# Will this change to a Trainium2 kernel pass its check?

The kernel runs 3 model parts in a row (aimv2, helium, llama1b) on the 8 cores of one Trainium2 chip. It is written with Tile and Bass and kept as a source tree under src/, which a build step joins into one file. The check builds it, runs it in the instruction-level simulator with the race detector on, and compares the outputs with a reference. The source before the change passes.

## The change

~~~diff
--- a/src/common/stream.py
+++ b/src/common/stream.py
@@ -3,17 +3,21 @@
     def __init__(self, tc):
         self.tc, self.nc = tc, tc.nc
         self.ring = [tc.alloc_semaphore(f"load{i}") for i in range(RING)]
+        self.total = [0] * RING
         self.next = 0
-    def load(self, name, loads, queue="sync", after=()):
+    def load(self, name, loads, queue="sync", after=(), window=0):
         done, count, engine = {}, {}, getattr(self.nc, queue)
         with self.tc.tile_critical(name=name, done=done):
             if after:
                 engine.keepalive_nop([engine.lower_ap(t[:]) for t in after])
                 done[self.ring[self.next % RING], 16] = [t[:] for t in after]
             for tensor, dst, src in loads:
-                i = self.next % RING
+                i, behind = self.next % RING, (self.next - window) % RING
+                if window:
+                    engine.wait_ge(self.ring[behind], count.get(behind, self.total[behind]))
                 self.next += 1
                 count[i] = count.get(i, 0) + 16
+                self.total[i] += 16
                 engine.dma_start(dst, src).then_inc(self.ring[i], 16)
                 done.setdefault((self.ring[i], count[i]), []).append(tensor[:])
 
--- a/src/helium/loads.py
+++ b/src/helium/loads.py
@@ -1,16 +1,19 @@
 from src.common.types import P
 from src.helium.config import HEADS
+WINDOW = 3
 def load_front(k, b, half, after):
     ins, loads = k.ins, []
     w, first = ((b.wqkv, 0), (b.wtwin, 1024))[half]
     for c, n, name in ((0, HEADS * P, "helium_w_q"), (HEADS * P, P, "helium_w_k"), (HEADS * P + P, P, "helium_w_v")):
         src = ins[name][first : first + 1024, :].rearrange("(k p) c -> p k c", p=P)
-        loads.append((w, w[:, :, c : c + n], src))
+        step = 4 if n > P else 8
+        loads += [(w, w[:, i : i + step, c : c + n], src[:, i : i + step, :]) for i in range(0, 8, step)]
     if half:
         for raw, name in ((b.cosn, "helium_cos"), (b.sinn, "helium_sin")):
             loads.append((raw, raw[:], ins[name][:, :].rearrange("(t p) c -> p t c", p=P)))
-    k.stream.load("load_helium", loads, after=after)
+    k.stream.load("load_helium", loads, after=after, window=WINDOW if after else 0)
 def load_back(k, b, after):
     src = k.ins["helium_w_o"][:, :].rearrange("(k p) c -> p k c", p=P)
-    k.stream.load("load_helium_o", [(b.wo, b.wo[:, i : i + 8, :], src[:, i : i + 8, :]) for i in (0, 8)], after=after)
+    k.stream.load("load_helium_o", [(b.wo, b.wo[:, i : i + 4, :], src[:, i : i + 4, :]) for i in range(0, 16, 4)],
+                  after=after, window=WINDOW)
 
--- a/src/helium/qkv.py
+++ b/src/helium/qkv.py
@@ -5,19 +5,24 @@
 N = HEADS + 1
 def heads(ap):
     return ap[:, 0 : N * P].rearrange("p (h c) -> p h c", h=N)
-def products(k, a, b, t):
+def products(k, a, b, t, part):
     nc, number = k.nc, RAW[t % 2]
     received, z = z_tile(a, t)
     raw = k.bank[number]
-    k.take(k.pe, number)
-    k.pe.wait(*(b.at.get(("added", j)) for j in range(KT)))
-    for h in range(N):
+    if part == 0:
+        k.take(k.pe, number)
+        k.pe.wait(*(b.at.get(("added", j)) for j in range(KT)))
+    for h in (range(HEADS), range(HEADS, N))[part]:
         inst = matmul.accumulate(nc, raw[:, h * P : (h + 1) * P], [(b.wqkv[:, j, h * P : (h + 1) * P], z[:, j, :]) for j in range(KT)])
-    b.at["valued", t] = n = k.pe.add(matmul.accumulate(nc, raw[:, N * P :], [(z[:, j, :], b.wqkv[:, j, N * P :]) for j in range(KT)]))
+    if part:
+        inst = matmul.accumulate(nc, raw[:, N * P :], [(z[:, j, :], b.wqkv[:, j, N * P :]) for j in range(KT)])
+    b.at["multiplied", t] = k.pe.add(inst)
     k.pe.over(received, b.wqkv, raw)
+def rounded(k, b, t):
+    raw = k.bank[RAW[t % 2]]
     k.take(k.act, ("qkb", t % 2))
-    k.act.wait(n)
-    b.at["rounded", t] = k.act.add(nc.scalar.copy(b.qkb[t % 2][:], raw[:, 0 : N * P]))
+    k.act.wait(b.at["multiplied", t])
+    b.at["rounded", t] = k.act.add(k.nc.scalar.copy(b.qkb[t % 2][:], raw[:, 0 : N * P]))
     k.act.over(raw, b.qkb[t % 2])
 def swap(k, b, t):
     number = SWAPPED[t % 2]
@@ -28,7 +33,7 @@
     k.pe.over(b.qkb[t % 2], k.bank[number])
 def values(k, b, t):
     raw = k.bank[RAW[t % 2]]
-    k.act.wait(b.at["valued", t], b.at["rooted", t])
+    k.act.wait(b.at["multiplied", t], b.at["rooted", t])
     b.at["scaled", t] = k.act.add(k.nc.scalar.activation(b.v[:, t, :], raw[:, N * P :], ACT.Copy, scale=b.r[t][:]))
     k.act.over(raw, b.v, b.r[t])
 def rotate(k, b, t):
--- a/src/llama1b/loads.py
+++ b/src/llama1b/loads.py
@@ -1,19 +1,25 @@
 from src.common.types import P
 from src.llama1b.config import FIRST, HEAD, HEADS, KT, SEQS
+WINDOW = 3
 def load_cache(k, c, which, after):
     tensor, name = {"k": (c.kc, "llama1b_k_past"), "v": (c.vc, "llama1b_v_past")}[which]
     src = k.ins[name][:, 0, :, :].rearrange("b (p t) e -> p b t e", p=P)
-    k.stream.load("load_cache", [(tensor, tensor[:, b : b + 4], src[:, b : b + 4]) for b in range(0, SEQS, 4)], after=after)
+    k.stream.load("load_cache", [(tensor, tensor[:, b : b + 4], src[:, b : b + 4]) for b in range(0, SEQS, 4)],
+                  after=after, window=WINDOW)
 def load_front(k, c, after):
     ins, loads = k.ins, []
     for first, n, name in ((0, HEADS * HEAD, "q"), (HEADS * HEAD, HEAD, "k"), ((HEADS + 1) * HEAD, HEAD, "v")):
         src = ins[f"llama1b_w_{name}"][:, :].rearrange("(k p) c -> p k c", p=P)
-        for w, tiles in ((c.wqkv[0], slice(0, FIRST)), (c.wqkv[1], slice(FIRST, KT))):
-            loads.append((w, w[:, :, first : first + n], src[:, tiles, :]))
+        for w, at, end in ((c.wqkv[0], 0, FIRST), (c.wqkv[1], FIRST, KT)):
+            step = 5 if n > HEAD else KT
+            for i in range(at, end, step):
+                tiles = slice(i, min(i + step, end))
+                loads.append((w, w[:, tiles.start - at : tiles.stop - at, first : first + n], src[:, tiles, :]))
     for raw, name in ((c.cosn, "cos"), (c.sinn, "sin")):
         loads.append((raw, raw[:], ins[f"llama1b_{name}"][0:1, :].to_broadcast([SEQS, 32])))
-    k.stream.load("load_llama1b", loads, after=after)
+    k.stream.load("load_llama1b", loads, after=after, window=WINDOW)
 def load_back(k, c, after):
     src = k.ins["llama1b_w_o"][:, :].rearrange("(k p) c -> p k c", p=P)
-    k.stream.load("load_llama1b_o", [(c.wo, c.wo[:, i : i + 8, :], src[:, i : i + 8, :]) for i in (0, 8)], after=after)
+    k.stream.load("load_llama1b_o", [(c.wo, c.wo[:, i : i + 4, :], src[:, i : i + 4, :]) for i in range(0, 16, 4)],
+                  after=after, window=WINDOW)
 
--- a/src/schedule.py
+++ b/src/schedule.py
@@ -65,6 +65,8 @@
         CUT,
         (consts.rest,),
         CUT,
+        (gains.turn, 7, 2),
+        CUT,
     ]
 def aimv2(k, a, b, c):
     t1, t2, t3, t0 = 1, 2, 3, 0
@@ -77,18 +79,19 @@
         on_dve(t1), (m, a, t1), (m_send, a, t1), (w, a, t2), (warm, 6, 1), on_act(t2), (e, a, t0), (m, a, t2), (m_send, a, t2),
         (w, a, t3), (warm, 5, 2), on_dve(t3), (m, a, t3), (m_send, a, t3), (w, a, t0), (warm, 6, 1), on_act(t0),
         (o, a, t1), (o_send, a, t1), (m, a, t0), (m_send, a, t0), (warm, 4, 1), (o, a, t2), (o_send, a, t2),
-        (warm, 4, 4), (sq, a, t1, k.dve), (u, a, t1, 0), (u, a, t1, 1), (sums, a, t1), (sq, a, t2, k.dve), (roots, a, t1),
-        (o, a, t3), (o_send, a, t3), (o, a, t0), (o_send, a, t0), (act, a, t1),
-        (h_loads.load_front, b, 1, [a.x1s[t0]]), (h_loads.load_back, b, []),
-        (u, a, t2, 0), (sums, a, t2), (roots, a, t2), (turn, a, t1), (u, a, t2, 1), (act, a, t2), (sq, a, t3, k.act), (down, a, t1), (a_down.send, a, t1),
-        (u, a, t3, 0), (sums, a, t3), (roots, a, t3), (turn, a, t2), (u, a, t3, 1), (act, a, t3), (sq, a, t0, k.act), (down, a, t2), (a_down.send, a, t2),
-        CUT, (gains.turn, 1, 2), CUT,
+        (h_loads.load_front, b, 1, [a.x1s[t2]]),
+        (o, a, t3), (o_send, a, t3), (warm, 4, 4),
+        (sq, a, t1, k.dve), (u, a, t1, 0), (o, a, t0), (o_send, a, t0), (u, a, t1, 1), (sums, a, t1),
+        (sq, a, t2, k.dve), (roots, a, t1), (act, a, t1), (h_loads.load_back, b, []),
+        (u, a, t2, 0), (sums, a, t2), (roots, a, t2), (turn, a, t1), (u, a, t2, 1), (act, a, t2), (down, a, t1), (a_down.send, a, t1),
+        (sq, a, t3, k.dve), (h_weights.add_up, b, range(2)),
+        (u, a, t3, 0), (sums, a, t3), (roots, a, t3), (turn, a, t2), (u, a, t3, 1), (act, a, t3), (down, a, t2), (a_down.send, a, t2),
+        (h_weights.add_up, b, range(2, 4)),
         (a_fold.run, a, t1), (a_fold.send, a, t1), (a_fold.rows, a, t1),
-        (l_loads.load_cache, c, "k", [a.ys[t1]]),
+        (h_weights.add_up, b, range(4, 8)), (l_loads.load_cache, c, "k", [a.ys[t1]]),
         (turn, a, t3), (down, a, t3), (a_down.send, a, t3),
-        (h_weights.add_up, b, range(4)),
+        (sq, a, t0, k.act), (h_weights.angles, b),
         (a_fold.run, a, t2), (a_fold.send, a, t2), (a_fold.rows, a, t2),
-        (h_weights.add_up, b, range(4, 8)), (h_weights.angles, b),
         (l_loads.load_front, c, [a.ys[t2]]),
     ]
 def helium(k, a, b, c):
@@ -98,31 +101,31 @@
         return [(h_qkv.swap, b, t), (h_norm.tables, b, t), (h_qkv.values, b, t), (h_qkv.rotate, b, t), (h_project.own_columns, a, b, t)]
     def mix(t):
         return [(h_att.mix, b, t, 0), (h_att.mix, b, t, 1), (h_att.send, b, t)]
-    def norm(t):
-        return [(h_norm.squares, a, b, t), (h_norm.sums, b, t), (h_norm.roots, b, t)]
-    scores, weights, mixed = h_att.scores, h_att.weights, h_att.mix
+    def front(t):
+        return [(h_norm.squares, a, b, t), (h_qkv.products, a, b, t, 0), (h_norm.sums, b, t), (h_norm.roots, b, t),
+                (h_qkv.products, a, b, t, 1), (h_qkv.rounded, b, t)]
+    scores, weights = h_att.scores, h_att.weights
     keys = l_cache.steps(k, c)
     return [
-        (h_qkv.products, a, b, 0), *norm(0),
-        (sums, a, t0), (roots, a, t0), (u, a, t0, 0), *rotate(0), (u, a, t0, 1), (act, a, t0),
-        (a_fold.run, a, t3), (a_fold.send, a, t3),
-        (l_loads.load_cache, c, "v", [b.qkT]), (l_loads.load_back, c, []),
-        (scores, b, 0, 0), (scores, b, 0, 1), (weights, b, 0, 0), (weights, b, 0, 1), (turn, a, t0), *mix(0),
-        (a_fold.rows, a, t3), (down, a, t0), (a_down.send, a, t0),
-        (h_qkv.products, a, b, 1), *norm(1),
+        *front(0), *rotate(0),
+        (sums, a, t0), (roots, a, t0), (u, a, t0, 0), (scores, b, 0, 0), (scores, b, 0, 1), (weights, b, 0, 0), (weights, b, 0, 1),
+        *mix(0), (u, a, t0, 1), (act, a, t0),
+        (a_fold.run, a, t3), (a_fold.send, a, t3), (a_fold.rows, a, t3),
+        (l_loads.load_cache, c, "v", [b.mixs[0]]), (l_loads.load_back, c, []),
+        *front(1), (turn, a, t0), (down, a, t0), (a_down.send, a, t0),
         (h_project.run, b, 0), (l_enter.pick, b, c), (l_enter.send, c),
-        (l_qkv.tables, c), *rotate(1), *keys[:2],
+        *rotate(1), *keys[:2], (scores, b, 1, 0), (scores, b, 1, 1), (warm, 3, 2),
         (l_enter.gain, c), (l_enter.sums, c), (l_enter.roots, c), (l_qkv.products, c),
-        (scores, b, 1, 0), (scores, b, 1, 1), (weights, b, 1, 0), (l_qkv.rotate, c), *keys[2:],
-        (l_scores.spread, c), (weights, b, 1, 1), (l_scores.scores, c), *mix(1),
-        (h_qkv.products, a, b, 2), (l_scores.weights, c), *norm(2), (l_mix.turn, c), (l_mix.values, c), (l_mix.lift, c), (l_mix.send, c),
-        *rotate(2),
+        (weights, b, 1, 0), (weights, b, 1, 1), (l_qkv.tables, c), (l_qkv.rotate, c), *mix(1), *keys[2:],
+        (l_scores.spread, c), (l_scores.scores, c),
+        *front(2), (l_scores.weights, c), *rotate(2), (l_mix.turn, c), (l_mix.values, c), (l_mix.lift, c), (l_mix.send, c),
+        (scores, b, 2, 0), (scores, b, 2, 1), (weights, b, 2, 0), (weights, b, 2, 1), *mix(2),
         (h_project.run, b, 1), (h_project.send_all, b, 1),
-        (scores, b, 2, 0), (scores, b, 2, 1), (weights, b, 2, 0), (weights, b, 2, 1),
-        (l_project.run, b, c), (l_project.send, c), *mix(2),
-        (a_fold.run, a, t0), (a_fold.rows, a, t0), (a_fold.send_rows, a, 1, 2, 3, 0), (h_project.send, b, 0),
+        (l_project.run, b, c), (l_project.send, c),
+        (a_fold.run, a, t0), (a_fold.rows, a, t0),
         (h_project.run, b, 2), (h_project.send_all, b, 2),
+        (a_fold.send_rows, a, 1, 2, 3, 0), (h_project.send, b, 0),
+        (l_project.store, c), (h_project.store_all, b, 1), (h_project.store_all, b, 2),
         (a_fold.store, a, 1, 2, 3, 0), (h_project.store, b, 0),
-        (l_project.store, c), (h_project.store_all, b, 1), (h_project.store_all, b, 2),
     ]
 
~~~

## Review

The diff reorders src/schedule.py heavily, splits h_qkv.products and moves l_qkv.tables behind weights. Which order of steps does the unchanged schedule give around the aimv2 and helium lists?

~~~text
$ cat -n src/schedule.py | sed -n '1,80p'
1	from contextlib import ExitStack
2	from src.aimv2 import attention as a_att
3	from src.aimv2 import fold as a_fold
4	from src.aimv2 import loads as a_loads
5	from src.aimv2 import mlp_down as a_down
6	from src.aimv2 import mlp_up as a_up
7	from src.aimv2 import norm as a_norm
8	from src.aimv2 import plan as a_plan
9	from src.aimv2 import project as a_project
10	from src.aimv2 import qkv as a_qkv
11	from src.common import arena, consts, exchange, gains
12	from src.common.core import Core
13	from src.common.play import CUT, play
14	from src.common.warm import warm
15	from src.helium import attention as h_att
16	from src.helium import loads as h_loads
17	from src.helium import norm as h_norm
18	from src.helium import plan as h_plan
19	from src.helium import project as h_project
20	from src.helium import qkv as h_qkv
21	from src.helium import weights as h_weights
22	from src.llama1b import cache as l_cache
23	from src.llama1b import enter as l_enter
24	from src.llama1b import loads as l_loads
25	from src.llama1b import mix as l_mix
26	from src.llama1b import plan as l_plan
27	from src.llama1b import project as l_project
28	from src.llama1b import qkv as l_qkv
29	from src.llama1b import scores as l_scores
30	def run(tc, ins, outs):
31	    with ExitStack() as stack:
32	        k = Core(tc, ins, outs, stack)
33	        k.pid = k.nc.gpsimd.partition_id()
34	        a = a_plan.Plan(k.arena)
35	        b = h_plan.Plan(k.arena, a.receive_end)
36	        c = l_plan.Plan(k.arena, b.work_end, b.receive_end)
37	        k.gains = gains.Gains(k.arena, k.consts.end, arena.CONSTS_END)
38	        k.own_slot = (k.nc.vector.partition_id() % 4) * 2
39	        with exchange.opened(tc, a.received + b.received + c.received, 32) as k.exchange, tc.manual_schedule():
40	            play(k, "enter", enter(k, a, b))
41	            play(k, "aimv2", aimv2(k, a, b, c))
42	            play(k, "helium", helium(k, a, b, c))
43	def enter(k, a, b):
44	    act, dve = k.act, k.dve
45	    return [
46	        (a_loads.load_entry, a),
47	        (consts.first,),
48	        CUT,
49	        (warm, 7, 16),
50	        (a_norm.squares, a, 0, act), (a_norm.squares, a, 1, dve), (a_norm.squares, a, 2, act), (a_norm.squares, a, 3, act),
51	        (a_norm.roots, a, 0, (0,)), (a_norm.scale, a, 0),
52	        (a_norm.turn, a, 0), (a_norm.copy, a, 0, dve), (warm, 7, 1), (a_norm.turn, a, 1), (a_norm.copy, a, 1, act),
53	        CUT,
54	        (warm, 7, 2), (gains.turn, 7, 1),
55	        CUT,
56	        (a_norm.roots, a, 2, (2, 3)), (a_norm.scale, a, 2), (a_qkv.gains, a, dve, range(2)),
57	        (warm, 7, 2), (a_norm.turn, a, 2), (a_norm.copy, a, 2, act), (a_norm.turn, a, 3), (a_norm.copy, a, 3, dve),
58	        (a_loads.load_rest, a),
59	        (h_loads.load_front, b, 0, []),
60	        (a_qkv.gains, a, act, range(2, 4)), (a_qkv.gains, a, dve, range(4, 8)),
61	        (a_qkv.products, a),
62	        (a_up.gains, a, dve, a.wg, range(8)), (a_up.gains, a, act, a.wu, range(4)),
63	        (a_up.gains, a, act, a.wu, (6, 7)), (a_up.gains, a, dve, a.wu, (4, 5)),
64	        (a_qkv.copies, a),
65	        CUT,
66	        (consts.rest,),
67	        CUT,
68	    ]
69	def aimv2(k, a, b, c):
70	    t1, t2, t3, t0 = 1, 2, 3, 0
71	    s, e, w, m, m_send = a_att.scores, a_att.exponents, a_att.weights, a_att.mix, a_att.send
72	    on_dve, on_act = (lambda t: (a_att.copy, a, t, k.dve)), (lambda t: (a_att.copy, a, t, k.act))
73	    o, o_send = a_project.run, a_project.send
74	    u, sums, roots, act, turn, down, sq = a_up.products, a_up.sums, a_up.roots, a_up.activate, a_up.turn, a_down.run, a_up.squares
75	    return [
76	        (s, a, t1), (s, a, t2), (s, a, t3), (s, a, t0), (e, a, t1), (e, a, t2), (warm, 4, 2), (w, a, t1), (e, a, t3), (warm, 5, 2),
77	        on_dve(t1), (m, a, t1), (m_send, a, t1), (w, a, t2), (warm, 6, 1), on_act(t2), (e, a, t0), (m, a, t2), (m_send, a, t2),
78	        (w, a, t3), (warm, 5, 2), on_dve(t3), (m, a, t3), (m_send, a, t3), (w, a, t0), (warm, 6, 1), on_act(t0),
79	        (o, a, t1), (o_send, a, t1), (m, a, t0), (m_send, a, t0), (warm, 4, 1), (o, a, t2), (o_send, a, t2),
80	        (warm, 4, 4), (sq, a, t1, k.dve), (u, a, t1, 0), (u, a, t1, 1), (sums, a, t1), (sq, a, t2, k.dve), (roots, a, t1),
~~~

src/schedule.py lines 30-42 show three play calls over one Core with Plans a, b, c, b being given a.receive_end and c being given b.work_end and b.receive_end; what CUT does was not shown. Where does the helium Plan lay b.wtwin, b.wo, b.cosn, b.qkb and r?

~~~text
$ cat -n src/helium/plan.py | sed -n '1,80p'
1	from src.common import arena
2	from src.common.places import Places, per
3	from src.common.types import BF16, CORES, F32, P
4	from src.helium.config import COLUMNS, HEADS, KT, OUT, OUT_KT, TILES
5	WEIGHTS = {
6	    "wqkv": ([P, KT, COLUMNS], BF16),
7	    "wtwin": ([P, KT, COLUMNS], BF16),
8	    "wo": ([P, OUT_KT, OUT], BF16),
9	}
10	WORK = {
11	    "cosn": ([P, TILES, 64], BF16),
12	    "sinn": ([P, TILES, 64], BF16),
13	    "cosf": ([P, TILES, 64, 2], F32),
14	    "sinf": ([P, TILES, 64, 2], F32),
15	    "qkT": ([P, HEADS + 1, TILES * P], BF16),
16	    "v": ([P, TILES, P], BF16),
17	    **per(TILES, "zown", [P, 2, P], BF16),
18	    **per(TILES, "table", [P, 2, P], F32),
19	    **per(TILES, "diag", [P, P], F32),
20	    **per(2, "qkb", [P, 3 * P], BF16),
21	    **per(TILES, "mixs", [P, HEADS, P], BF16),
22	    **per(TILES, "ys", [P, OUT], BF16),
23	    **per(TILES, "mean", [P, 1], F32),
24	    **per(TILES, "r", [P, 1], F32),
25	    **per(TILES * HEADS, "nmax", [P, 1], F32),
26	    **per(TILES * HEADS, "rsum", [P, 1], F32),
27	    **per(TILES * HEADS, "rinv", [P, 1], F32),
28	}
29	SOFTMAX = {**per(3, "P", [P, TILES * P], BF16), **per(3, "PT", [P, TILES, P], BF16)}
30	SQUARES = per(2, "sq", [P, KT, P], BF16)
31	ROTARY = {"turnA": ([P, 3, P], F32), "turnB": ([P, 3, P], F32)}
32	RECEIVE = {
33	    **per(TILES, "mixR", [P, CORES, HEADS, P], BF16),
34	    **per(TILES, "yN", [P, CORES, OUT], BF16),
35	}
36	class Plan(Places):
37	    def __init__(self, arena_, receive_at):
38	        super().__init__(arena_, "h_")
39	        self.at = {}
40	        self.lay(WEIGHTS, arena.WEIGHTS2, arena.WEIGHTS2_END)
41	        self.work_end = self.lay(WORK, arena.WORK2, arena.WORK2_END)
42	        self.lay(ROTARY, self.lay(SOFTMAX, arena.SOFTMAX1, arena.HEADS1), arena.HEADS1)
43	        self.lay(SQUARES, arena.HEADS1, arena.HIDDEN1)
44	        self.receive_end = self.receive(RECEIVE, receive_at, arena.RECEIVE_END)
~~~

src/helium/plan.py lines 40-43 lay WEIGHTS at arena.WEIGHTS2, WORK at WORK2, SOFTMAX with ROTARY in SOFTMAX1-HEADS1 and SQUARES in HEADS1-HIDDEN1, so sharing with aimv2 depends on the arena. Which byte values do these names have in src/common/arena.py, imported there, and does the arena guard reuse?

~~~text
$ cat -n src/common/arena.py | sed -n '1,70p'
1	from src.common.types import BF16, F32, P
2	SLAB = 206 * 1024
3	BANKS = 8
4	K = 1024
5	ENTRY, ENTRY_KEYS, ENTRY_END = 0, 16 * K, 24 * K
6	WEIGHTS1, WEIGHTS1_END = 24 * K, 49 * K
7	WORK1, WORK1_END = 49 * K, 88 * K
8	SOFTMAX1 = WORK1
9	HEADS1 = WORK1 + 8 * K
10	HIDDEN1 = WORK1 + 12 * K
11	WORK3, WORK3_END = WORK1_END - 11 * K, WORK1_END
12	WEIGHTS2, WEIGHTS2_END = 88 * K, 112 * K
13	TWIN2, TWIN2_END = WEIGHTS2 + 8 * K, WEIGHTS2 + 16 * K
14	WORK2, WORK2_END = 112 * K, 132 * K
15	CONSTS, CONSTS_END = 132 * K, 136 * K
16	RECEIVE, RECEIVE_END = 136 * K, 206 * K
17	assert RECEIVE_END <= SLAB
18	class Arena:
19	    def __init__(self, nc, stack):
20	        self.nc = nc
21	        self.slab = stack.enter_context(nc.sbuf_tensor("slab", [P, SLAB // 2], BF16))
22	        self.base = nc.sbuf_base - SLAB
23	        self.bank = [stack.enter_context(nc.psum_tensor(f"bank{i}", [P, 512], F32)) for i in range(BANKS)]
24	        self.used = {}
25	    def place(self, name, shape, dtype, at, end=SLAB):
26	        size = 2 if dtype == BF16 else 4
27	        for n in shape[1:]:
28	            size *= n
29	        assert at % 64 == 0 and at + size <= end, (name, at, size, end)
30	        tensor = self.nc.alloc_sbuf_tensor_at(name, list(shape), dtype, offset=self.base + at)
31	        self.used[name] = (at, at + size)
32	        return tensor, -(-(at + size) // 64) * 64
33	    def lay(self, places, at, end, prefix=""):
34	        out = {}
35	        for name, (shape, dtype) in places.items():
36	            out[name], at = self.place(prefix + name, shape, dtype, at, end)
37	        return out, at
38	def wide(bank):
39	    return bank.bitcast(BF16)
~~~

src/common/arena.py lines 5-16 answer the values: WEIGHTS2 is 88K-112K with TWIN2 96K-104K inside it, WORK2 112K-132K, SOFTMAX1 and HEADS1 lie in WORK1, WORK3 is 77K-88K; place asserts alignment and the end (line 29), but does not check for reuse. Which tile groups of aimv2 and llama1b use these regions?

~~~text
$ grep -rnE '(arena\.(TWIN|WEIGHTS|WORK|SOFTMAX|HEADS|HIDDEN|ENTRY)|self\.lay\(|^(WEIGHTS|WORK|SOFTMAX|SCRATCH|CACHE|TWIN|[A-Z]+) = \{|KT, HEADS|at\[.*\] = .*sent)' src
src/aimv2/plan.py:5:ENTRY = {
src/aimv2/plan.py:11:WEIGHTS = {
src/aimv2/plan.py:19:SOFTMAX = {**per(TILES, "P", [P, TOKENS], BF16), **per(TILES, "PT", [P, TILES, P], BF16)}
src/aimv2/plan.py:20:HEADS = {
src/aimv2/plan.py:25:ROWS = {
src/aimv2/plan.py:30:WORK = {
src/aimv2/plan.py:46:DOWN = {**per(TILES, "dns", [P, KT, P], BF16), **per(TILES, "hidT", [P, 3, P], BF16)}
src/aimv2/plan.py:47:RECEIVE = {
src/aimv2/plan.py:58:        self.lay(ENTRY, arena.ENTRY, arena.ENTRY_END)
src/aimv2/plan.py:59:        self.lay(SQUARES, arena.ENTRY_KEYS, arena.ENTRY_END)
src/aimv2/plan.py:60:        self.lay(WEIGHTS, arena.WEIGHTS1, arena.WEIGHTS1_END)
src/aimv2/plan.py:61:        self.lay(SOFTMAX, arena.SOFTMAX1, arena.HEADS1)
src/aimv2/plan.py:62:        self.lay(HEADS, arena.HEADS1, arena.HIDDEN1)
src/aimv2/plan.py:63:        self.lay(WORK, self.lay(ROWS, arena.HIDDEN1, arena.WORK3), arena.WORK3)
src/aimv2/plan.py:64:        self.lay(DOWN, arena.WORK3, arena.WORK3_END)
src/common/consts.py:5:PLACES = {
src/common/places.py:16:        at = self.lay(places, at, end)
src/build.py:155:LOADED = {}
src/llama1b/plan.py:5:CACHE = {
src/llama1b/plan.py:12:BACK = {"wo": ([P, KT, OUT], BF16)}
src/llama1b/plan.py:13:ANGLES = {"cosn": ([SEQS, 32], BF16), "sinn": ([SEQS, 32], BF16)}
src/llama1b/plan.py:14:WORK = {
src/llama1b/plan.py:39:RECEIVE = {"xR": ([P, CORES, 2, SEQS], BF16), "mixR": ([P, CORES, 2, SEQS], BF16), "yN": ([SEQS, CORES, OUT], BF16)}
src/llama1b/plan.py:44:        self.lay(CACHE, arena.ENTRY, arena.ENTRY_END)
src/llama1b/plan.py:45:        self.lay(FRONT_A, arena.TWIN2, arena.TWIN2_END)
src/llama1b/plan.py:46:        self.lay(FRONT_B, arena.WEIGHTS1, arena.WEIGHTS1 + 6 * arena.K)
src/llama1b/plan.py:47:        self.lay(BACK, arena.RECEIVE, arena.RECEIVE + 8 * arena.K)
src/llama1b/plan.py:48:        self.lay(ANGLES, work_at, arena.WORK2_END)
src/llama1b/plan.py:49:        self.lay(WORK, arena.WORK3, arena.WORK3_END)
src/helium/plan.py:5:WEIGHTS = {
src/helium/plan.py:10:WORK = {
src/helium/plan.py:29:SOFTMAX = {**per(3, "P", [P, TILES * P], BF16), **per(3, "PT", [P, TILES, P], BF16)}
src/helium/plan.py:31:ROTARY = {"turnA": ([P, 3, P], F32), "turnB": ([P, 3, P], F32)}
src/helium/plan.py:32:RECEIVE = {
src/helium/plan.py:40:        self.lay(WEIGHTS, arena.WEIGHTS2, arena.WEIGHTS2_END)
src/helium/plan.py:41:        self.work_end = self.lay(WORK, arena.WORK2, arena.WORK2_END)
src/helium/plan.py:42:        self.lay(ROTARY, self.lay(SOFTMAX, arena.SOFTMAX1, arena.HEADS1), arena.HEADS1)
src/helium/plan.py:43:        self.lay(SQUARES, arena.HEADS1, arena.HIDDEN1)
~~~

The grep printed aimv2, helium and llama1b plan lines: llama1b FRONT_A reuses TWIN2 and WORK lies in WORK3 with aimv2 DOWN; RAW banks and at keys were not shown. The diff moves l_qkv.tables behind l_qkv.products: what do tables, products and rotate write, wait for and which banks do they take?

~~~text
$ cat -n src/llama1b/qkv.py | sed -n '1,60p'
1	from src.common import matmul
2	from src.common.types import ACT, ALU
3	from src.llama1b.config import COLUMNS, HEAD, HEADS, KT, SEQS
4	BANK = 3
5	N = HEADS + 1
6	def tables(k, c):
7	    g, pool = k.nc.gpsimd, k.pool
8	    for i, sign in enumerate((-1.0, 1.0)):
9	        pool.add(g.tensor_copy(c.cosf[:, i, :], c.cosn[:]))
10	        pool.add(g.tensor_scalar(c.sinf[:, i, :], c.sinn[:], sign, None, ALU.mult))
11	    pool.add(g.memset(c.spread[:], 0.0))
12	    pool.over(c.cosn, c.sinn, c.cosf, c.sinf, c.spread)
13	def products(k, c):
14	    nc, bank = k.nc, k.bank[BANK]
15	    k.take(k.pe, BANK)
16	    k.pe.wait(c.at["gained"])
17	    n = k.pe.add(matmul.accumulate(nc, bank[0:SEQS, 0:COLUMNS], [(c.xg[:, i, :], c.w_tile(i)) for i in range(KT)]))
18	    k.pe.over(c.xg, *c.wqkv)
19	    k.act.wait(n, c.at["rooted"])
20	    c.at["raw"] = k.give(k.act.add(nc.scalar.activation(c.raw[:], bank[0:SEQS, 0:COLUMNS], ACT.Copy, scale=c.r[:])), BANK)
21	    k.act.over(bank, c.r, c.raw)
22	def rotate(k, c):
23	    nc, dve = k.nc, k.dve
24	    heads = c.raw[:, 0 : N * HEAD].rearrange("b (h s e) -> b h s e", h=N, s=2)
25	    cos = c.cosf[:].unsqueeze(1).to_broadcast([SEQS, N, 2, 32])
26	    turnA, turnB = (x[:].rearrange("b h (s e) -> b h s e", s=2) for x in (c.turnA, c.turnB))
27	    dve.wait(c.at["raw"])
28	    dve.add(nc.vector.tensor_tensor(turnA, heads, cos, ALU.mult))
29	    for s in range(2):
30	        sin = c.sinf[:, s, :].unsqueeze(1).to_broadcast([SEQS, N, 32])
31	        n = dve.add(nc.vector.tensor_tensor(turnB[:, :, s, :], heads[:, :, 1 - s, :], sin, ALU.mult))
32	    c.at["vnew"] = dve.add(nc.vector.tensor_copy(c.vnew[:], c.raw[:, N * HEAD :]))
33	    dve.over(c.raw, c.cosf, c.sinf, c.vnew)
34	    dve.wait(n)
35	    c.at["rotated"] = dve.add(nc.vector.tensor_tensor(c.turned[:], c.turnA[:], c.turnB[:], ALU.add))
36	    dve.over(c.turnA, c.turnB, c.turned)
~~~

src/llama1b/qkv.py line 27 lets rotate wait only on c.at["raw"], whereas tables writes c.cosf and c.sinf on gpsimd (lines 9-10) and publishes no at key; the over at line 12 is unexplained. What do take and give of Core, imported at src/schedule.py line 12, actually order?

~~~text
$ cat -n src/common/core.py | sed -n '1,80p'
1	from src.common.arena import Arena
2	from src.common.consts import Consts
3	from src.common.lanes import Lanes
4	from src.common.stream import Stream
5	class Core(Lanes):
6	    def __init__(self, tc, ins, outs, stack):
7	        super().__init__(tc)
8	        self.nc, self.ins, self.outs = tc.nc, ins, outs
9	        self.arena = Arena(tc.nc, stack)
10	        self.bank = self.arena.bank
11	        self.consts = Consts(self.arena, self.touched)
12	        self.stream = Stream(tc)
13	        self.exchange = None
14	        self.held, self.busy = {}, set()
15	    def take(self, lane, *names):
16	        self.wait_for(lane, *names)
17	        for name in names:
18	            if isinstance(name, int):
19	                assert name not in self.busy, f"bank {name} is still in use"
20	                self.busy.add(name)
21	    def wait_for(self, lane, *names):
22	        assert not self.busy & set(names), f"of banks {names} one is still in use"
23	        lane.wait(*(self.held.get(name) for name in names))
24	    def give(self, mark, *names):
25	        for name in names:
26	            self.held[name] = mark
27	            self.busy.discard(name)
28	        return mark
~~~

src/llama1b/qkv.py line 16 lets products wait on c.at["gained"], a key set elsewhere, likely in the l_enter.gain step that the diff now runs before l_qkv.tables. Which engine sets this key in src/llama1b/enter.py, and did its count once cover the gpsimd table writes?

~~~text
$ cat -n src/llama1b/enter.py | sed -n '1,60p'
1	from src.common import matmul, norms
2	from src.common.types import ALU, P
3	from src.llama1b.config import EPS, GAIN, KT, SEQS, STAT
4	BANK = 3
5	def pick(k, b, c):
6	    nc, bank = k.nc, k.bank[BANK]
7	    k.take(k.pe, BANK)
8	    k.pe.wait(b.at["projected", 0])
9	    for j in range(2):
10	        inst = nc.tensor.matmul(bank[:, j * SEQS : (j + 1) * SEQS], b.ys[0][:, j * P : (j + 1) * P], k.consts.pick[:], start=True, stop=True)
11	    n = k.pe.add(inst)
12	    k.pe.over(b.ys[0])
13	    k.act.wait(n)
14	    k.give(k.act.add(nc.scalar.copy(c.xs[:], bank[:, 0 : 2 * SEQS].rearrange("p (j c) -> p j c", j=2))), BANK)
15	    k.act.over(bank, c.xs)
16	def send(k, c):
17	    k.exchange.gather(c.xR[:], c.xs[:], "R p j c -> S p R j c")
18	def gain(k, c):
19	    x = c.xR[:].rearrange("p r j c -> p (r j) c")
20	    columns = k.consts.gains2[:, GAIN : GAIN + KT].unsqueeze(2).to_broadcast([P, KT, SEQS])
21	    c.at["gained"] = k.dve.add(k.nc.vector.tensor_tensor(c.xg[:], x, columns, ALU.mult))
22	    k.dve.over(c.xg)
23	    c.at["squared"] = k.dve.add(k.nc.vector.tensor_tensor(c.sq[:], x, x, ALU.mult))
24	    k.dve.over(c.xR, c.sq)
25	def sums(k, c):
26	    bank, column = k.bank[BANK], k.consts.stat[:, STAT : STAT + 1]
27	    k.take(k.pe, BANK)
28	    k.pe.wait(c.at["squared"])
29	    c.at["summed"] = k.pe.add(matmul.accumulate(k.nc, bank[0:SEQS, 0:1], [(c.sq[:, i, :], column) for i in range(KT)]))
30	    k.pe.over(c.sq, bank)
31	def roots(k, c):
32	    k.dve.wait(c.at["summed"])
33	    n = k.give(k.dve.add(norms.add_eps(k.nc.vector, c.mean[:], k.bank[BANK][0:SEQS, 0:1], EPS)), BANK)
34	    k.dve.over(k.bank[BANK])
35	    k.pool.wait(n)
36	    c.at["rooted"] = k.pool.add(norms.inverse_root(k, c.r[:], c.mean[:]))
37	    k.pool.over(c.mean, c.r)
~~~

Those lines answer both: core.py tracks only banks and named holds; enter.py line 21 sets gained on k.dve, while line 36 sets rooted on k.pool, which qkv.py line 19 waits for; tables formerly preceded it. What do add, wait and over do in Lanes, from src/common/lanes.py, and does over add waits?

~~~text
$ cat -n src/common/lanes.py | sed -n '1,80p'
1	from contextlib import contextmanager
2	from dataclasses import dataclass
3	@dataclass(frozen=True)
4	class Mark:
5	    lane: "Lane"
6	    section: int
7	    n: int
8	class Lane:
9	    def __init__(self, tc, engine, name):
10	        self.engine, self.sem = engine, tc.alloc_semaphore(name)
11	        self.n, self.section, self.done = 0, 0, None
12	    def begin(self, section, done):
13	        self.n, self.section, self.done = 0, section, done
14	    def add(self, inst):
15	        inst.then_inc(self.sem, 1)
16	        self.n += 1
17	        return Mark(self, self.section, self.n)
18	    def wait(self, *marks):
19	        for m in marks:
20	            if m is not None and m.section == self.section:
21	                self.engine.wait_ge(m.lane.sem, m.n)
22	    def over(self, *tensors):
23	        self.done.setdefault((self.sem, self.n), []).extend(t[:] for t in tensors)
24	class Lanes:
25	    def __init__(self, tc):
26	        nc = tc.nc
27	        self.tc, self.sections = tc, 0
28	        self.touched = {}
29	        self.pe = Lane(tc, nc.tensor, "pe")
30	        self.act = Lane(tc, nc.scalar, "act")
31	        self.dve = Lane(tc, nc.vector, "dve")
32	        self.pool = Lane(tc, nc.gpsimd, "pool")
33	        self.all = (self.pe, self.act, self.dve, self.pool)
34	    @contextmanager
35	    def section(self, name):
36	        self.sections += 1
37	        self.touched.clear()
38	        done = {}
39	        for lane in self.all:
40	            lane.begin(self.sections, done)
41	        with self.tc.tile_critical(name=name, done=done):
42	            yield
43	            for lane in self.all:
44	                if lane.n:
45	                    lane.over(*self.touched.values())
~~~

src/common/lanes.py lines 18-23 show that wait adds just the wait_ge of marks in the same section and over just fills the done map of the tile_critical. Does src/common/play.py, imported by the schedule, run tables and rotate of the new helium list in one section, or reorder or split the steps?

~~~text
$ cat -n src/common/play.py | sed -n '1,70p'
1	CUT = "cut"
2	OUTSIDE = ("send", "store", "load")
3	def play(k, name, steps):
4	    inside, count = [], 0
5	    def flush():
6	        nonlocal count
7	        if inside:
8	            with k.section(f"{name}{count}"):
9	                for fn, *args in inside:
10	                    fn(k, *args)
11	            inside.clear()
12	            count += 1
13	    for step in steps:
14	        if step == CUT:
15	            flush()
16	        elif step[0].__name__.split("__")[-1].startswith(OUTSIDE):
17	            flush()
18	            step[0](k, *step[1:])
19	        else:
20	            inside.append(step)
21	    flush()
~~~

src/common/play.py lines 3-21 keep step order and cut sections at CUT, send, store and load, so tables and rotate share one section. The diff's wait in stream.py uses count of one load or the running total: how do lib files treat semaphores of a tile_critical's done map, cleared, rebased or absolute?

~~~text
$ grep -rnE '(tile_critical|rebas|sem_clear|clear_sem|sem_base|semaphore.*(reset|clear|zero|relative)|(reset|clear|zero|relative).*semaphore|done\b.*(sem|dict)|critical.*done)' lib/concourse
(library or docs, not printed)
~~~

The grep pointed to lib/concourse/tile_rust.pyi lines 735 and 849-854 for pool semaphores and tile_critical; whether values are cleared or rebased was not yet shown. What do lines 849-915 there say about done thresholds, waits inside the body and totals from earlier bodies, as stream.py's new wait_ge needs?

~~~text
$ cat -n lib/concourse/tile_rust.pyi | sed -n '849,925p'
(library or docs, not printed)
~~~

Lines 849-855 in tile_rust.pyi gave just the signature of tile_critical, not the treatment of counts, so the load totals stay undecided. Do the docs pages state, for alloc_semaphore and tile_critical with done=, whether counts start from zero in each body and what a wait on a past total does?

~~~text
$ grep -rnE '(done=|done map|tile_critical.*(semaphore|count)|alloc_semaphore|(semaphore|count)s? .*(from zero|since|rebase|each (body|section)|section'"'"'s start|entry))' docs
(library or docs, not printed)
~~~

The docs grep answered the count question: 02-tile.md lines 147 and 157 count listed semaphores from section entry. RING was not read, so a wait on a ring semaphore listed later in one load stays open. In qkv.py, tables and rotate have no ordering wait. Does the check report this pair?

## Verdict

1. The diff moves l_qkv.tables from before l_enter.roots to directly before l_qkv.rotate. Both stand in one section: play.py lines 13-20 flush at CUT, send, store and load steps, and none stands between them.
2. Writers: tables writes c.cosf and c.sinf on gpsimd (qkv.py lines 9-10) and stores no mark. Reader: rotate reads them on nc.vector (lines 25-31) after waiting for c.at["raw"] (line 27).
3. Before: enter.py line 36 sets c.at["rooted"] on the pool lane after tables. The act copy waits for it (qkv.py line 19) and gives raw, so rotate was ordered behind tables through pool, act and dve.
4. Now: roots and products precede tables, so rooted is a pool mark from before the table writes, and raw, an act mark, reaches no later pool count. A mark holds the count at its add (lanes.py lines 14-21). With tables and rotate adjacent, no wait emitted between them can cover tables. over (lines 22-23) just fills the done map; 02-tile.md line 118 says that Tile adds no waits between the instructions of a body. The reads race with the writes.
5. Open: the load window. Listed semaphores count from entry, so a running total is too large if the same load lists that semaphore later; RING was not read, so a deadlock remains possible. The c.spread reader, the banks, the earlier sq, wtwin and wo orders and the sends other than l_enter.send were not opened.
6. The unordered cosf and sinf accesses weigh most: data race.

Forecast: data race.

## The check

~~~text
tile_stack_aimv2_helium_llama1b.py: 43 modules, 1501 lines
E   concourse.bass_interp.WorkerRaceCondition: Worker process crashed during simulation: 1 (exit code 1), 2 (exit code 1), 3 (exit code 1), 4 (exit code 1), 5 (exit code 1), 6 (exit code 1), 7 (exit code 1), 8 (exit code 1)
E   Worker 1 raised bass_rust.RaceCondition: Single-core race (core 0)
E   READ(timed_kernel/l_cosf_296) without proper synchronization with prior op WRITE(timed_kernel/l_cosf_296) which is Pool instruction #36, but this READ is only synchronized with Pool instructions through #35.
E   Prior Instruction I-1844 :  PL TensorCopy wait:S[load21]>=32 out=[dt.float32@timed_kernel/l_cosf_296_set:[[64, 16], [1, 32]]] in=[dt.bfloat16@timed_kernel/l_cosn_294_set:[[32, 16], [1, 32]]]  update:S[pool]++1 layer=timed_kernel
E   Current Instruction I-1850 : DVE TensorTensor wait:S[DMAHOSTGEN2_88]>=48 out=[dt.float32@timed_kernel/l_turnA_302_set:[[320, 16], [1, 320]]] in=[dt.float32@timed_kernel/l_raw_301_set:[[384, 16], [1, 320]], dt.float32@timed_kernel/l_cosf_296_set:[[64, 16], [0, 5], [1, 64]]] op=AluOpType.mult  update:S[dve]++1 layer=timed_kernel
E   Prior WRITE AP: PhysicalAccessPattern(ap=[[64, 16], [1, 32]], offset=0, dtype=dt.float32, dynamic_ap_info=None, memref='timed_kernel/l_cosf_296', memsetref='timed_kernel/l_cosf_296_set', shape_register=None, bass_ap=None)
E   Current READ AP: PhysicalAccessPattern(ap=[[64, 16], [0, 5], [1, 64]], offset=0, dtype=dt.float32, dynamic_ap_info=None, memref='timed_kernel/l_cosf_296', memsetref='timed_kernel/l_cosf_296_set', shape_register=None, bass_ap=None)
E   Shadow view of prior WRITE:948
E   Shadow view of current READ:990
E   Prior Instruction Traceback:
E     File "test_sim_stack_aimv2_helium_llama1b.py", line 1161, in test_tile_stack_aimv2_helium_llama1b
E       _rtest()
E     File "test_sim_stack_aimv2_helium_llama1b.py", line 867, in test_tile_stack_aimv2_helium_llama1b
E       _ret = tile_stack_aimv2_helium_llama1b_kernel(tc, ins, outs)
E     File "src/main.py:14, in tile_stack_aimv2_helium_llama1b_kernel
E       schedule__run(tc, ins, outs)
E     File "src/schedule.py:42, in schedule__run
E       common_play__play(k, "helium", schedule__helium(k, a, b, c))
E     File "src/common/play.py:17, in common_play__play
E       flush()
E     File "src/common/play.py:10, in flush
E       fn(k, *args)
E     File "src/llama1b/qkv.py:9, in llama1b_qkv__tables
E       pool.add(g.tensor_copy(c.cosf[:, i, :], c.cosn[:]))
E   Current Instruction Traceback:
E     File "test_sim_stack_aimv2_helium_llama1b.py", line 1161, in test_tile_stack_aimv2_helium_llama1b
E       _rtest()
E     File "test_sim_stack_aimv2_helium_llama1b.py", line 867, in test_tile_stack_aimv2_helium_llama1b
E       _ret = tile_stack_aimv2_helium_llama1b_kernel(tc, ins, outs)
E     File "src/main.py:14, in tile_stack_aimv2_helium_llama1b_kernel
E       schedule__run(tc, ins, outs)
E     File "src/schedule.py:42, in schedule__run
E       common_play__play(k, "helium", schedule__helium(k, a, b, c))
E     File "src/common/play.py:17, in common_play__play
E       flush()
E     File "src/common/play.py:10, in flush
E       fn(k, *args)
E     File "src/llama1b/qkv.py:28, in llama1b_qkv__rotate
E       dve.add(nc.vector.tensor_tensor(turnA, heads, cos, common_types__ALU.mult))
E   caused by RuntimeError: in instruction I-1850: OpDebugInfo(OpDebugInfoData { op_name: None, tensorizer_id: None, filename: Some("tile_stack_aimv2_helium_llama1b.py"), lineno: Some(1290), bass_funcname: Some("llama1b_qkv__rotate"), kernel_name: Some("test_tile_stack_aimv2_helium_llama1b:timed_kernel"), 
E   (The other workers' errors are in this exception's `raised`, and on stderr.)
1 failed
~~~

## Finding the cause

The check reports rotate at src/llama1b/qkv.py:28 reading l_cosf on DVE while tables at line 9 writes it on Pool, which answers the question with yes. The same tables step also clears c.spread at line 11. Which engine writes or reads c.spread in src/llama1b/scores.py, the l_scores module of the diff, and behind which marks?

~~~text
$ cat -n src/llama1b/scores.py | sed -n '1,50p'
1	from src.common import softmax
2	from src.common.arena import wide
3	from src.common.types import ACT, ALU
4	from src.llama1b.config import HEAD, HEADS, PAIRS, PAST, ROWS, SCALE, SEQS
5	TURN, PASTS, NEW = 3, 2, 3
6	def spread(k, c):
7	    nc, pe, act = k.nc, k.pe, k.act
8	    bank, ident = k.bank[TURN], k.consts.ident
9	    k.take(pe, TURN)
10	    pe.wait(c.at["rotated"])
11	    out = wide(bank)[:, 0 : (HEADS + 1) * SEQS].rearrange("p (h b) -> p h b", h=HEADS + 1)
12	    for h in range(HEADS + 1):
13	        for s in range(2):
14	            inst = nc.tensor.transpose(out[s * HEAD : (s + 1) * HEAD, h, :], c.turned[:, h, :], ident[0:SEQS, 0:SEQS])
15	    n = pe.add(inst)
16	    pe.over(c.turned)
17	    act.wait(n)
18	    matrix = c.spread[:].rearrange("p (j c) -> p j c", j=PAIRS)
19	    for s in range(2):
20	        rows = slice(s * HEAD, (s + 1) * HEAD)
21	        src = out[rows, 0:HEADS, s::2].rearrange("p h j -> p j h")
22	        act.add(nc.scalar.activation(matrix[rows, :, 4 * s : 4 * s + HEADS], src, ACT.Copy, scale=SCALE))
23	    c.at["spread"] = k.give(act.add(nc.scalar.copy(c.knew[:], out[:, HEADS, :])), TURN)
24	    act.over(bank, c.spread, c.knew)
25	def scores(k, c):
26	    nc, pe = k.nc, k.pe
27	    past, new, ident = k.bank[PASTS], k.bank[NEW], k.consts.ident
28	    k.take(pe, PASTS, NEW)
29	    pe.wait(c.at["spread"], *(c.at[x] for x in c.at if x[0] == "keys"))
30	    for j in range(PAIRS):
31	        one = dict(start=j == 0, stop=j == PAIRS - 1)
32	        inst = nc.tensor.matmul(past[0:ROWS, :], c.spread[:, j * ROWS : (j + 1) * ROWS], c.keysT[:, j, :], **one)
33	    c.at["scored"] = pe.add(inst)
34	    for j in range(PAIRS):
35	        nc.tensor.matmul(new[0:ROWS, 0:SEQS], c.spread[:, j * ROWS : (j + 1) * ROWS], c.knew[:], start=j == 0, stop=False)
36	    c.at["scored new"] = pe.add(nc.tensor.matmul(new[0:ROWS, 0:SEQS], ident[0:ROWS, 0:ROWS], k.consts.own_key[:], start=False, stop=True))
37	    pe.over(c.spread, c.knew, c.keysT, past, new)
38	def weights(k, c):
39	    nc, act, dve = k.nc, k.act, k.dve
40	    past, new = k.bank[PASTS], k.bank[NEW]
41	    dve.wait(c.at["scored"])
42	    dve.add(softmax.negated_max(nc, c.nmax[:, 0:1], past[0:ROWS, :]))
43	    dve.wait(c.at["scored new"])
44	    n = dve.add(softmax.negated_max(nc, c.nmax[:, 1:2], new[0:ROWS, 0:SEQS]))
45	    dve.wait(n)
46	    n = dve.add(nc.vector.tensor_tensor(c.nmax[:, 2:3], c.nmax[:, 0:1], c.nmax[:, 1:2], ALU.min))
47	    act.wait(n)
48	    act.add(softmax.exponents(nc, c.weights[:, 0:PAST], past[0:ROWS, :], c.nmax[:, 2:3], c.rsum[:, 0:1]))
49	    n = act.add(softmax.exponents(nc, c.weights[:, PAST:], new[0:ROWS, 0:SEQS], c.nmax[:, 2:3], c.rsum[:, 1:2]))
50	    k.give(n, PASTS, NEW)
~~~

src/llama1b/scores.py lines 10-24 show that act writes c.spread behind pe.wait for rotated, but the diff puts *mix(1) with its h_att.send step between rotate and spread, so play flushes there and that wait emits nothing (lanes.py line 20). A pool mark taken after the memset and awaited by rotate orders the table writes before rotate. Does the kernel pass with that mark and wait added?

The race detector names DVE instruction I-1850, the first tensor_tensor of rotate (src/llama1b/qkv.py:28), reading l_cosf, and Pool instruction #36, the tensor_copy of tables at line 9; DVE is ordered with Pool through #35 alone. rotate waits for c.at["raw"], whose act copy waits for c.at["rooted"], a pool mark of enter.roots (enter.py:36). While tables stood ahead of roots, that mark covered its writes. The change of src/schedule.py puts (l_qkv.tables, c) directly before (l_qkv.rotate, c), behind roots and products, so the marks are older than the writes, and no lane wait covers them. The act writes of c.spread in scores.py:22 stand in a later section, behind the send step of mix(1); tables lists c.spread in the done map of its own section (qkv.py:12).

~~~diff
--- a/src/llama1b/qkv.py
+++ b/src/llama1b/qkv.py
@@ -8,7 +8,7 @@
     for i, sign in enumerate((-1.0, 1.0)):
         pool.add(g.tensor_copy(c.cosf[:, i, :], c.cosn[:]))
         pool.add(g.tensor_scalar(c.sinf[:, i, :], c.sinn[:], sign, None, ALU.mult))
-    pool.add(g.memset(c.spread[:], 0.0))
+    c.at["tabled"] = pool.add(g.memset(c.spread[:], 0.0))
     pool.over(c.cosn, c.sinn, c.cosf, c.sinf, c.spread)
 def products(k, c):
     nc, bank = k.nc, k.bank[BANK]
@@ -24,7 +24,7 @@
     heads = c.raw[:, 0 : N * HEAD].rearrange("b (h s e) -> b h s e", h=N, s=2)
     cos = c.cosf[:].unsqueeze(1).to_broadcast([SEQS, N, 2, 32])
     turnA, turnB = (x[:].rearrange("b h (s e) -> b h s e", s=2) for x in (c.turnA, c.turnB))
-    dve.wait(c.at["raw"])
+    dve.wait(c.at["raw"], c.at["tabled"])
     dve.add(nc.vector.tensor_tensor(turnA, heads, cos, ALU.mult))
     for s in range(2):
         sin = c.sinf[:, s, :].unsqueeze(1).to_broadcast([SEQS, N, 32])
~~~

The race on l_cosf should go away, since rotate on DVE waits for the pool mark after the last write of tables. The kernel likely passes; the load window and other moved steps were not read in full, so another fault behind this race remains possible.

~~~text
tile_stack_aimv2_helium_llama1b.py: 43 modules, 1501 lines
Relative error of output 0 in the simulator: 4.038e-03
Relative error of output 1 in the simulator: 6.257e-03
Relative error of output 2 in the simulator: 7.532e-03
1 passed
~~~

The fix was run again with one part left out at a time (lines of the changed kernel):
- src/llama1b/qkv.py:11: needed; without it: E   KeyError: 'tabled'
- src/llama1b/qkv.py:27: needed; without it: E   concourse.bass_interp.WorkerRaceCondition: Worker process crashed during simulation: 2 (exit code 1), 3 (exit code 1), 4 (exit code 1), 5 (exit code 1), 6 (exit code 1), 7 (exit code 1), 8 (exit c

## Why

In src/llama1b/qkv.py, tables writes c.cosf and c.sinf on Pool, and rotate reads them on DVE. The change placed tables in src/schedule.py directly before rotate, behind enter.roots and products. rotate waited for c.at["raw"], an act mark whose copy waits for c.at["rooted"], a Pool mark now older than the table writes. The run raised RaceCondition: the read of l_cosf was synchronized with Pool through #35, the write being #36. With a mark at the c.spread memset and a wait for it in rotate, the kernel passed; without the wait, a WorkerRaceCondition came back, its tensor not printed. The runs do not isolate c.sinf or c.spread.

In these runs, rotate's read of c.cosf held where its chain of waits reached a Pool mark taken after the table writes, and raced where that mark was taken before them.

Read before the verdict: src/schedule.py:1-80, src/helium/plan.py:1-80, src/common/arena.py:1-70, src/llama1b/qkv.py:1-60, src/common/core.py:1-80, src/llama1b/enter.py:1-60, src/common/lanes.py:1-80, src/common/play.py:1-70, lib/concourse/tile_rust.pyi:849-925.
